# Will this change to a Trainium2 kernel pass its check?

The kernel runs 3 model parts in a row (opt, t5dec, granited) on the 8 cores of one Trainium2 chip. It is written with Tile and Bass and kept as a source tree under src/, which a build step joins into one file. The check builds it, runs it in the instruction-level simulator with the race detector on, and compares the outputs with a reference. The source before the change passes.

## The change

~~~diff
--- a/src/common/vectors.py
+++ b/src/common/vectors.py
@@ -1,10 +1,10 @@
 from src.common.consts import boot, const
 from src.common.kit import BF16, F32, G, J, P
 class ByFeature:
-    def __init__(self, kit, vectors):
-        self.kit, self.count = kit, {name: v.shape[0] for name, v in vectors.items()}
+    def __init__(self, kit, name, vectors, ring):
+        self.kit, self.name, self.count = kit, name, {name: v.shape[0] for name, v in vectors.items()}
         self.rows = J * sum(self.count.values())
-        self.raw = kit.arena.tile("row", [self.rows, 4 * P], BF16, 1)
+        self.raw = kit.arena.place(f"raw_{name}", kit.arena.plan[ring][0], [self.rows, 4 * P], BF16)
         at = 0
         for name, v in vectors.items():
             n = J * self.count[name]
@@ -16,7 +16,7 @@
         cols = self.raw[:].rearrange("n (p g) -> n g p", g=G)
         for g in range(G):
             kit.nc.tensor.transpose(ps[:, g * rows : (g + 1) * rows], cols[:, g, :], kit.ident[:rows, :rows])
-        out = const(kit, "v_features", [P, rows // J, J * G], F32)
+        out = const(kit, f"v_{self.name}", [P, rows // J, J * G], F32)
         kit.nc.vector.tensor_copy(out=out[:].rearrange("p n (j g) -> p (n j) g", g=G), in_=ps[:, : G * rows].rearrange("p (g n) -> p n g", g=G))
         at, parts = 0, {}
         for name, n in self.count.items():
--- a/src/opt/chain.py
+++ b/src/opt/chain.py
@@ -8,15 +8,17 @@
 from src.opt.config import CHUNKS, EPS, LAYERS, SCALE
 class Opt:
     def __init__(self, kit):
-        self.kit, self.xs, self.v, self.done, self.result = kit, None, None, Counter(), {}
+        self.kit, self.xs, self.v, self.done, self.result = kit, None, {}, Counter(), {}
         self.stage = Counter()
         self.hids = Permits(2)
     def own_tokens(self):
-        yield from self.kit.stream.need("optxown")
-        yield lambda: self.done[0, "projected"] > 0
+        yield from self.kit.stream.need("optown")
         self.xs = intake.own_tokens(self.kit)
     def take_vectors(self, v):
-        kit, self.v = self.kit, v
+        kit = self.kit
+        self.v |= v
+        if "b_q" not in v:
+            return
         b = const(kit, "o_bq8", [P, LAYERS, 2], F32)
         kit.nc.vector.tensor_scalar(out=b[:], in0=v["b_q"], scalar1=SCALE, scalar2=None, op0=ALU.mult)
         v["b_q"] = b
@@ -32,7 +34,6 @@
         return (yield from residual.share(self.kit, CHUNK, h, c))
     def added(self, c, l, step, bias, m, name):
         kit, tiles = self.kit, range(m.shape[1])
-        yield lambda: self.xs is not None
         new = residual.own(kit, CHUNK, 2 * c + step)
         residual.add_bias(kit, CHUNK, self.xs[c], self.v[bias][:, l, :], new)
         reads = [m, *kit.stream.tiles[name]]
@@ -42,10 +43,11 @@
     def chain(self, c):
         kit, s, done = self.kit, self.kit.stream, self.done
         for l in range(LAYERS):
-            if l:
+            if l or c:
+                yield lambda: self.xs is not None
                 h = yield from self.normed(c, l, "g_a", "b_a")
             else:
-                h = yield from intake.normed(kit, c, lambda: self.v and (self.v["g_a"][:, 0, :], self.v["b_a"][:, 0, :]))
+                h = yield from intake.normed(kit, lambda: (self.v["g_a"][:, 0, :], self.v["b_a"][:, 0, :]))
             yield lambda: l == 0 or done[l - 1, "attended"] == CHUNKS
             if c == 0:
                 self.cache = attention.Cache(kit)
--- a/src/opt/intake.py
+++ b/src/opt/intake.py
@@ -5,25 +5,19 @@
 from src.common.weave import Soon
 from src.opt.config import CHUNKS, EPS
 OWN = CHUNKS * CHUNK.n
-STAGED = [("row", 0), ("t_ck", 0), ("t_cv", 0)]
-def rows(kit, c):
-    ring, k = STAGED[c]
-    tile = kit.arena.place(f"x_rows{c}", kit.arena.plan[ring][k], [P, D], BF16)
-    src = kit.ins["opt_x"][c * P : (c + 1) * P, :]
-    kit.stream.fill(tile, [(tile[:, a : a + D // 2], src[:, a : a + D // 2]) for a in (0, D // 2)])
+WARM = 36
+def first_rows(kit):
+    tile = kit.arena.place("x_rows", kit.arena.plan["t_ck"][0], [P, D], BF16)
+    kit.stream.fill(tile, [(tile[:, a : a + D // 2], kit.ins["opt_x"][:P, a : a + D // 2]) for a in (0, D // 2)])
     return tile
 def own_rows(kit):
     raw = kit.arena.place("x_raw", kit.arena.plan["o_hid"][0], [OWN, D], BF16)
     x, pid = kit.ins["opt_x"], kit.nc.sync.partition_id()
     spans = [(0, FIRST, 0), (FIRST, CHUNK.n - FIRST, CORES * FIRST)] + [(c * CHUNK.n, CHUNK.n, c * P) for c in (1, 2)]
-    for at, own, first in spans:
-        kit.nc.sync.dma_start(out=raw[at : at + own, :], in_=x[bass.ds(pid * own + first, own), :])
+    kit.stream.fill(raw, [(raw[at : at + own, :], x[bass.ds(pid * own + first, own), :]) for at, own, first in spans])
     return raw
-def plan(kit, *names):
-    for n in names:
-        kit.stream.plan(f"optx{n}", 0, lambda n=n: own_rows(kit) if n == "own" else rows(kit, n))
 def own_tokens(kit):
-    raw, ps, out = kit.stream.get("optxown"), kit.arena.turn(), []
+    raw, ps, out = kit.stream.get("optown"), kit.arena.turn(), []
     for k, cols in enumerate(by_feature(raw[:])):
         kit.flip(ps[:, k * OWN : (k + 1) * OWN], cols)
     turned = ps[:, : 16 * OWN].rearrange("p (k c i) -> p c k i", c=CHUNKS, i=CHUNK.n)
@@ -32,20 +26,24 @@
         kit.nc.vector.tensor_copy(out=CHUNK.grid(x[:]), in_=turned[:, c])
         out.append(x)
     return out
-def normed(kit, c, gain_bias):
-    nc, out = kit.nc, kit.boxes.full(c)
-    yield from kit.stream.need(f"optx{c}")
-    x = kit.stream.get(f"optx{c}")
+def warm(kit):
+    acc = kit.arena.acc()
+    for n in range(WARM):
+        kit.nc.tensor.matmul(acc[:, :P], lhsT=kit.ident[:], rhs=kit.ident[:], start=True, stop=True)
+def normed(kit, gain_bias):
+    nc, out = kit.nc, kit.boxes.full(0)
+    yield from kit.stream.need("optx")
+    x = kit.stream.get("optx")
     norm.rows(kit, x[:], EPS)
     yield Soon(5.5)
-    yield lambda: gain_bias() is not None
+    warm(kit)
     gain, bias = gain_bias()
-    order, cols, slots = kit.ident if c else kit.order_0, by_feature(x[:]), CHUNK.slots(out)
+    cols, slots = by_feature(x[:]), CHUNK.slots(out)
     for first in range(0, len(cols), 4):
         acc, tiles = kit.arena.acc(), range(first, first + 4)
         parts = [acc[:, (k - first) * P : (k - first + 1) * P] for k in tiles]
         for k, part in zip(tiles, parts):
-            kit.mm(part, cols[k], order[:])
+            kit.mm(part, cols[k], kit.order_0[:])
         for k, part in zip(tiles, parts):
             g, b = gain[:, k : k + 1], bias[:, k : k + 1]
             if first % 8:
--- a/src/opt/weights.py
+++ b/src/opt/weights.py
@@ -1,17 +1,18 @@
 from src.common import vectors
 from src.common.kit import G, J, P
-def features(kit):
-    return {n: kit.ins["opt_" + n] for n in ("g_a", "b_a", "b_o", "g_m", "b_m", "b_down")}
+FIRST_VECTORS = ("g_a", "b_a")
+def features(kit, first):
+    return {n: kit.ins["opt_" + n] for n in (FIRST_VECTORS if first else ("b_o", "g_m", "b_m", "b_down"))}
 def biases(kit):
-    i = kit.ins
-    rows = [i["opt_" + n].rearrange("l (a p) -> (l a) p", p=P) for n in ("b_q", "b_k", "b_v")]
-    parts = [vectors.interleaved(kit, "b_up", i["opt_b_up"]), vectors.transposed(kit, "b_qkv", rows)]
-    yield [next(p) for p in parts]
-    up, cols = [next(p) for p in parts]
-    v = {"b_up": up}
-    for n, name in enumerate(("b_q", "b_k", "b_v")):
-        v[name] = cols[:, 4 * n : 4 * n + 4].rearrange("p (l a) -> p l a", a=2)
-    yield v
+    rows = [kit.ins["opt_" + n].rearrange("l (a p) -> (l a) p", p=P) for n in ("b_q", "b_k", "b_v")]
+    part = vectors.transposed(kit, "b_qkv", rows)
+    yield next(part)
+    cols = next(part)
+    yield {n: cols[:, 4 * a : 4 * a + 4].rearrange("p (l a) -> p l a", a=2) for a, n in enumerate(("b_q", "b_k", "b_v"))}
+def hidden_biases(kit):
+    part = vectors.interleaved(kit, "b_up", kit.ins["opt_b_up"])
+    yield next(part)
+    yield {"b_up": next(part)}
 def by_feature(w):
     return w.rearrange("(j p g) n -> p j (g n)", j=J, g=G)
 def square(kit, w):
--- a/src/schedule.py
+++ b/src/schedule.py
@@ -37,7 +37,7 @@
     def __init__(self, kit):
         self.kit = kit
         consts.identity(kit)
-        self.features = ByFeature(kit, opt_weights.features(kit) | t5_weights.features(kit))
+        self.features = ByFeature(kit, "first", opt_weights.features(kit, True), "x_out")
         self.biases = opt_weights.biases(kit)
         next(self.biases)
         consts.make(kit)
@@ -46,12 +46,10 @@
         self.loads()
     def loads(self):
         kit = self.kit
-        intake.plan(kit, 0)
-        opt_weights.plan_attention(kit, 0, "vk")
-        intake.plan(kit, "own", 1)
-        opt_weights.plan_attention(kit, 0, "q")
-        intake.plan(kit, 2)
-        opt_weights.plan_attention(kit, 0, "o")
+        kit.stream.plan("optx", 0, lambda: intake.first_rows(kit))
+        opt_weights.plan_attention(kit, 0, "v")
+        kit.stream.plan("optown", 0, lambda: intake.own_rows(kit))
+        opt_weights.plan_attention(kit, 0, "kqo")
         opt_weights.plan_up(kit, 0)
         kit.stream.plan("slower", 0, kit.stream.slower)
         t5_weights.plan_source_weights(kit)
@@ -73,13 +71,19 @@
         for c in (1, 2):
             w.add(lambda c=c: CHUNKS + self.opt.stage[c], self.opt.chain(c))
         w.add(LATE, self.turn_vectors())
-        w.add(LATE, self.opt.own_tokens())
+        w.add(CHUNKS - 1, self.opt.own_tokens())
         w.add(LATE, self.outputs())
         w.run()
     def turn_vectors(self):
-        self.vectors = self.features.turn()
-        yield
-        self.opt.take_vectors(self.vectors | next(self.biases))
+        kit = self.kit
+        yield 1.9
+        self.opt.take_vectors(self.features.turn() | next(self.biases))
+        features = ByFeature(kit, "features", opt_weights.features(kit, False) | t5_weights.features(kit), "x_out")
+        biases = opt_weights.hidden_biases(kit)
+        next(biases)
+        yield 12.0
+        self.vectors = features.turn()
+        self.opt.take_vectors(self.vectors | next(biases))
     def prepare(self):
         kit = self.kit
         yield lambda: self.opt.done[0, "projected"] == 3
~~~

## Review

No result has been printed yet; the change itself moves vector staging, token intake and bias loading. In which order does the schedule build the vectors, constants, stream plans and chains before the change?

~~~text
$ cat -n src/schedule.py | sed -n '1,80p'
1	from contextlib import ExitStack
2	from concourse import mybir
3	from src.common import collect, consts
4	from src.common.arena import Arena
5	from src.common.exchange import Exchange
6	from src.common.groups import CHUNK, FIRST
7	from src.common.kit import CORES, TABLES, P, Kit
8	from src.common.mailbox import Mailboxes
9	from src.common.pipeline import Pipeline
10	from src.common.stream import Stream
11	from src.common.vectors import ByFeature
12	from src.common.weave import Permits, Weaver
13	from src.granited import weights as granite_weights
14	from src.granited.layer import Granite
15	from src.layout import plan
16	from src.opt import intake
17	from src.opt import weights as opt_weights
18	from src.opt.chain import Opt
19	from src.t5dec import weights as t5_weights
20	from src.t5dec.layer import Layer as T5
21	SENDS = 60
22	E = mybir.EngineType
23	BY_HAND = {E.PE, E.Activation, E.DVE, E.Pool}
24	LOADS, CRITICAL, CHUNKS, SOURCE, KEYS, LATE = 0, 1, 10, 15, 16, 20
25	def run(tc, ins, outs):
26	    kit = Kit(tc, ins, outs)
27	    with ExitStack() as stack:
28	        kit.arena = Arena(kit, stack, plan())
29	        kit.boxes = Mailboxes(kit)
30	        kit.exchange = Exchange(kit, stack, kit.boxes.all, SENDS)
31	        kit.weaver, kit.stream, kit.pipeline = Weaver(kit), Stream(kit), Pipeline(kit)
32	        kit.rows, kit.scores = Permits(len(kit.arena.plan["row"])), Permits(2)
33	        stack.enter_context(tc.manual_schedule(engines=BY_HAND))
34	        kit.nc.scalar.preload_act_table_set(TABLES)
35	        Program(kit).run()
36	class Program:
37	    def __init__(self, kit):
38	        self.kit = kit
39	        consts.identity(kit)
40	        self.features = ByFeature(kit, opt_weights.features(kit) | t5_weights.features(kit))
41	        self.biases = opt_weights.biases(kit)
42	        next(self.biases)
43	        consts.make(kit)
44	        consts.masks(kit)
45	        self.opt = Opt(kit)
46	        self.loads()
47	    def loads(self):
48	        kit = self.kit
49	        intake.plan(kit, 0)
50	        opt_weights.plan_attention(kit, 0, "vk")
51	        intake.plan(kit, "own", 1)
52	        opt_weights.plan_attention(kit, 0, "q")
53	        intake.plan(kit, 2)
54	        opt_weights.plan_attention(kit, 0, "o")
55	        opt_weights.plan_up(kit, 0)
56	        kit.stream.plan("slower", 0, kit.stream.slower)
57	        t5_weights.plan_source_weights(kit)
58	        t5_weights.plan_source(kit, 0)
59	        opt_weights.plan_down(kit, 0)
60	        opt_weights.plan_attention(kit, 1, "vkqo")
61	        t5_weights.plan_source(kit, 1)
62	        opt_weights.plan_up(kit, 1)
63	        opt_weights.plan_down(kit, 1)
64	        for q in (2, 3):
65	            t5_weights.plan_source(kit, q)
66	        t5_weights.plan_layer(kit)
67	        granite_weights.plan(kit)
68	    def run(self):
69	        kit, w = self.kit, self.kit.weaver
70	        w.add(LOADS, kit.stream.loader())
71	        w.add(CRITICAL, self.critical())
72	        w.add(SOURCE, self.prepare())
73	        for c in (1, 2):
74	            w.add(lambda c=c: CHUNKS + self.opt.stage[c], self.opt.chain(c))
75	        w.add(LATE, self.turn_vectors())
76	        w.add(LATE, self.opt.own_tokens())
77	        w.add(LATE, self.outputs())
78	        w.run()
79	    def turn_vectors(self):
80	        self.vectors = self.features.turn()
~~~

Earlier lines of src/schedule.py stopped at line 80, inside turn_vectors. What do prepare, critical and outputs wait for, and which code after the chains reads the vectors attribute?

~~~text
$ cat -n src/schedule.py | sed -n '79,129p'
79	    def turn_vectors(self):
80	        self.vectors = self.features.turn()
81	        yield
82	        self.opt.take_vectors(self.vectors | next(self.biases))
83	    def prepare(self):
84	        kit = self.kit
85	        yield lambda: self.opt.done[0, "projected"] == 3
86	        self.t5 = T5(kit, self.vectors)
87	        kit.weaver.add(LATE, self.late_constants())
88	        yield
89	        yield from self.t5.mem.task()
90	    def late_constants(self):
91	        yield 60.0
92	        granite = Granite(self.kit, self.vectors["granite"][:, 0, :])
93	        yield 20.0
94	        granite.make()
95	        self.granite = granite
96	        self.kit.weaver.add(KEYS, self.granite.keys())
97	    def critical(self):
98	        kit, opt = self.kit, self.opt
99	        yield from opt.chain(0)
100	        self.x0 = collect.rounded(kit, CHUNK, opt.result[0], 0)
101	        x = yield from self.t5.task(self.x0, self.leave_attention)
102	        self.x1 = collect.rounded(kit, CHUNK, x, 1)
103	        yield lambda: self.late is not None
104	        kit.stream.extend(kit.arena.plan["w_rest"])
105	        kit.weaver.add(KEYS, self.t5_rows())
106	        yield from self.granite.task(CHUNK.grid(self.x1[:])[:, :, :FIRST], kit.outs[2][:, :])
107	    def leave_attention(self):
108	        assert self.opt.done[1, "attended"] == 3
109	        self.kit.stream.extend(self.kit.arena.plan["w_attention"])
110	    def spans(self, y, box):
111	        n = CORES * FIRST
112	        return [(0, FIRST, y[:n, :], box[:n, :]), (FIRST, CHUNK.n - FIRST, y[n:P, :], box[n:, :])]
113	    def t5_rows(self):
114	        box = self.kit.boxes.out_tiles[1]
115	        yield from collect.send(self.kit, CHUNK, self.x1, self.spans(self.kit.outs[1], box), lambda: self.granite.layer == 0)
116	        yield 8.0
117	        self.granite.own(box[: CORES * FIRST, :])
118	    late = granite = None
119	    def outputs(self):
120	        kit, opt, box, y0 = self.kit, self.opt, self.kit.boxes, self.kit.outs[0]
121	        yield lambda: 0 in opt.result
122	        yield from collect.send(kit, CHUNK, self.x0, self.spans(y0, box.out_tiles[0]))
123	        yield lambda: len(opt.result) == 3
124	        self.late = [collect.rounded(kit, CHUNK, opt.result[c], 1 + c) for c in (1, 2)]
125	        for c in (1, 2):
126	            span = (0, CHUNK.n, y0[c * P : (c + 1) * P, :], box.rows_tiles[c][:])
127	            used, lulls = kit.exchange.used, kit.lulls
128	            lull = lambda: kit.exchange.used > used + 2 and kit.lulls > lulls
129	            yield from collect.send(kit, CHUNK, self.late[c - 1], [span], lull, lambda: kit.exchange.arrived)
~~~

The schedule lines showed the loader and chains added to the weaver in one order. How does the weaver treat a yielded number, a yielded lambda, Soon, and the priorities given to add?

~~~text
$ cat -n src/common/weave.py | sed -n '1,40p'
1	class Soon(float):
2	    pass
3	class Task:
4	    def __init__(self, gen, rank):
5	        self.gen, self.rank, self.ready, self.cond, self.soon = gen, rank, 0.0, None, False
6	    def runnable(self):
7	        return self.cond is None or self.cond()
8	class Weaver:
9	    def __init__(self, kit):
10	        self.kit, self.now, self.tasks = kit, 0.0, []
11	    def add(self, rank, gen):
12	        task = Task(gen, rank if callable(rank) else lambda: rank)
13	        task.ready = self.now
14	        self.tasks.append(task)
15	    def pick(self):
16	        able = [t for t in self.tasks if t.runnable()]
17	        assert able, f"at {self.now:.0f} us every task waits for another"
18	        self.now = max(self.now, min(t.ready for t in able))
19	        return min((t for t in able if t.ready <= self.now), key=lambda t: (not t.soon, t.rank()))
20	    def run(self):
21	        while self.tasks:
22	            task = self.pick()
23	            before = self.kit.pe
24	            try:
25	                item = next(task.gen)
26	            except StopIteration:
27	                self.tasks.remove(task)
28	                item = None
29	            self.now += self.kit.pe - before
30	            task.soon = isinstance(item, Soon)
31	            task.cond, task.ready = (item, self.now) if callable(item) else (None, self.now + (item or 0.0))
32	class Permits:
33	    def __init__(self, n):
34	        self.open = list(range(n))
35	    def free(self):
36	        return bool(self.open)
37	    def take(self):
38	        return self.open.pop(0)
39	    def give(self, k):
40	        self.open.append(k)
~~~

What does the Opt chain read from the vectors, when, and what guards the reads of xs and of v before the change?

~~~text
$ cat -n src/opt/chain.py | sed -n '1,74p'
1	from collections import Counter
2	from src.common import norm, residual
3	from src.common.consts import const
4	from src.common.groups import CHUNK
5	from src.common.kit import ALU, BF16, F32, P
6	from src.common.weave import Permits
7	from src.opt import attention, ffn, intake, weights
8	from src.opt.config import CHUNKS, EPS, LAYERS, SCALE
9	class Opt:
10	    def __init__(self, kit):
11	        self.kit, self.xs, self.v, self.done, self.result = kit, None, None, Counter(), {}
12	        self.stage = Counter()
13	        self.hids = Permits(2)
14	    def own_tokens(self):
15	        yield from self.kit.stream.need("optxown")
16	        yield lambda: self.done[0, "projected"] > 0
17	        self.xs = intake.own_tokens(self.kit)
18	    def take_vectors(self, v):
19	        kit, self.v = self.kit, v
20	        b = const(kit, "o_bq8", [P, LAYERS, 2], F32)
21	        kit.nc.vector.tensor_scalar(out=b[:], in0=v["b_q"], scalar1=SCALE, scalar2=None, op0=ALU.mult)
22	        v["b_q"] = b
23	    def passed(self, l, *names):
24	        for n in names:
25	            self.done[l, n] += 1
26	            if self.done[l, n] == CHUNKS:
27	                self.kit.stream.free(f"opt{l}{n}")
28	    def normed(self, c, l, gain, bias):
29	        h = self.kit.arena.tile("h_own", [P, CHUNK.width], BF16, c)
30	        pair = lambda: (self.v[gain][:, l, :], self.v[bias][:, l, :])
31	        yield from norm.layer_norm(self.kit, CHUNK, self.xs[c][:], pair, EPS, h[:], c)
32	        return (yield from residual.share(self.kit, CHUNK, h, c))
33	    def added(self, c, l, step, bias, m, name):
34	        kit, tiles = self.kit, range(m.shape[1])
35	        yield lambda: self.xs is not None
36	        new = residual.own(kit, CHUNK, 2 * c + step)
37	        residual.add_bias(kit, CHUNK, self.xs[c], self.v[bias][:, l, :], new)
38	        reads = [m, *kit.stream.tiles[name]]
39	        rows = yield from residual.send_sums(kit, CHUNK, [m[:, a, :] for a in tiles], kit.stream.get(name), reads, c)
40	        self.stage[c] += 1
41	        self.xs[c] = residual.fold(kit, CHUNK, rows, new, new)
42	    def chain(self, c):
43	        kit, s, done = self.kit, self.kit.stream, self.done
44	        for l in range(LAYERS):
45	            if l:
46	                h = yield from self.normed(c, l, "g_a", "b_a")
47	            else:
48	                h = yield from intake.normed(kit, c, lambda: self.v and (self.v["g_a"][:, 0, :], self.v["b_a"][:, 0, :]))
49	            yield lambda: l == 0 or done[l - 1, "attended"] == CHUNKS
50	            if c == 0:
51	                self.cache = attention.Cache(kit)
52	            names = [f"opt{l}{n}" for n in "qkv"]
53	            yield from s.need(*names)
54	            bias = {n: self.v[n][:, l, :] for n in ("b_q", "b_k", "b_v")}
55	            q = yield from attention.project(kit, h, c, [s.get(n) for n in names], bias, self.cache)
56	            done[l, "projected"] += 1
57	            self.passed(l, *"qkv")
58	            yield lambda: done[l, "projected"] > c
59	            mix = yield from attention.mix(kit, q, c, self.cache)
60	            done[l, "attended"] += 1
61	            yield from s.need(f"opt{l}o")
62	            yield from self.added(c, l, 1, "b_o", mix, f"opt{l}o")
63	            self.passed(l, "o")
64	            h = yield from self.normed(c, l, "g_m", "b_m")
65	            yield from s.need(f"opt{l}up")
66	            yield self.hids.free
67	            slot = self.hids.take()
68	            hid = yield from ffn.hidden(kit, h, s.get(f"opt{l}up"), self.v["b_up"][:, l, :], slot)
69	            self.passed(l, "up")
70	            yield from s.need(f"opt{l}down")
71	            yield from self.added(c, l, 0, "b_down", hid, f"opt{l}down")
72	            self.hids.give(slot)
73	            self.passed(l, "down")
74	        self.result[c] = self.xs[c]
~~~

The chain lines 9 to 22 showed that the old take_vectors stored v itself, so the assignment of the scaled b_q was visible through self.v. Hazards named: shared bytes of x_out; missing v keys; and self.v |= v in take_vectors, after which v["b_q"] = b changes another dict. How does attention.project apply the bias of q and SCALE?

~~~text
$ cat -n src/opt/attention.py | sed -n '1,41p'
1	from src.common.attend import attend
2	from src.common.groups import CHUNK
3	from src.common.kit import ACT, ALU, BF16, P
4	from src.common.project import feature_major
5	from src.opt.config import COLS, SCALE
6	class Cache:
7	    def __init__(self, kit):
8	        self.k = kit.arena.tile("o_k", [P, 2, 384], BF16)
9	        self.v = kit.arena.tile("o_v", [P, 3, COLS], BF16)
10	def project(kit, h, c, w, bias, cache):
11	    nc, arena = kit.nc, kit.arena
12	    slots = CHUNK.slots(h)
13	    q = arena.tile("q", [P, 2, P], BF16, c)
14	    vt = arena.tile("o_vt", [P, 2, P], BF16, c)
15	    for name, mat in zip("vkq", (w[2], w[1], w[0])):
16	        acc = arena.acc()
17	        parts = [acc[:, a * P : (a + 1) * P] for a in range(2)]
18	        for a, part in enumerate(parts):
19	            feature_major(kit, CHUNK.tokens(part), mat, a * P, slots)
20	        for a, part in enumerate(parts):
21	            b = bias["b_" + name][:, a : a + 1]
22	            if name == "v":
23	                nc.vector.tensor_scalar(out=vt[:, a, :], in0=part, scalar1=b, scalar2=None, op0=ALU.add)
24	            else:
25	                out, scale = (q[:, a, :], SCALE) if name == "q" else (cache.k[:, a, c * P : (c + 1) * P], 1.0)
26	                nc.scalar.activation(out=out, in_=part, func=ACT.Identity, scale=scale, bias=b)
27	        yield
28	    tp = arena.turn()
29	    for a in range(2):
30	        kit.flip(tp[:, a * P : (a + 1) * P], vt[:, a, :])
31	    kit.evac(cache.v[:, c, :], tp[:, :COLS])
32	    yield 0.5
33	    return q
34	def mix(kit, q, c, cache):
35	    out = kit.arena.tile("mix", [P, 2, P], BF16, c)
36	    value = lambda j, head: cache.v[:, j, 64 * head : 64 * head + 64]
37	    yield kit.scores.free
38	    permit = kit.scores.take()
39	    yield from attend(kit, permit, q, cache.k, value, c + 1, kit.causal if c else kit.causal_0, out)
40	    kit.scores.give(permit)
41	    return out
~~~

Both raw tiles of the change are now placed at x_out, whose other users were not printed. Which lines of src name x_out, t_ck, t_cv, o_hid, b_q, SCALE or place tiles directly?

~~~text
$ grep -rnE 'x_out|t_ck|t_cv|o_hid|b_q|SCALE|\.place\(|"row"|boot\(' src
src/schedule.py:32:        kit.rows, kit.scores = Permits(len(kit.arena.plan["row"])), Permits(2)
src/common/norm.py:24:    squares = arena.place("n_squares", arena.plan["n_sq"][0], [P, D], BF16)
src/common/arena.py:20:        return self.place(f"{ring}{k}", offsets[k], shape, dtype)
src/common/mailbox.py:3:BOXES = [("box_rows", 4096, 3), ("box_full", 4096, 3), ("box_hidden", 2048, 1), ("box_out", 4096, 2)]
src/common/mailbox.py:10:        self.out_tiles = [tile("box_out", 2048) for _ in range(2)]
src/common/stream.py:50:        self.tiles[self.name].append(self.kit.arena.place(f"w{k}", self.offsets[k], [P, SLOT], BF16))
src/common/consts.py:12:    return arena.place(name, units[at], shape, dtype)
src/common/consts.py:13:def boot(kit, width=P, dtype=F32, rows=P):
src/common/consts.py:17:    ones = kit.ones = boot(kit)
src/common/consts.py:33:    wide = boot(kit, grp.n)
src/common/consts.py:49:    zeros, plain = boot(kit), boot(kit)
src/common/consts.py:54:    token, mixed, own = boot(kit), boot(kit), boot(kit, 1)
src/common/vectors.py:7:        self.raw = kit.arena.tile("row", [self.rows, 4 * P], BF16, 1)
src/common/vectors.py:29:    raw = boot(kit, n * m, BF16)
src/common/vectors.py:38:    raw = boot(kit, P, BF16)
src/common/collect.py:3:    x16 = kit.arena.tile("x_out", [P, grp.width], BF16, k)
src/common/collect.py:10:    rows = arena.tile("row", [grp.n, 2048], BF16, slot)
src/common/residual.py:10:    y = arena.tile("row", [grp.total, 2048], BF16, k)
src/t5dec/self_attention.py:5:from src.t5dec.config import COLS, SCALE
src/t5dec/self_attention.py:15:            kit.nc.scalar.activation(out=out, in_=part, func=ACT.Copy, scale=SCALE)
src/t5dec/config.py:2:SCALE = 0.125
src/t5dec/plan.py:2:    ("t_ck", 4096, 1),
src/t5dec/plan.py:3:    ("t_cv", 4096, 1),
src/t5dec/memory.py:7:        self.k = kit.arena.tile("t_ck", [P, 2, CORES * P], BF16)
src/t5dec/memory.py:8:        self.v = kit.arena.tile("t_cv", [P, CORES, COLS], BF16)
src/t5dec/memory.py:37:                mem = kit.arena.tile("row", [P, KT, P], BF16, slot)
src/t5dec/cross_attention.py:7:from src.t5dec.config import COLS, SCALE, SOURCE
src/t5dec/cross_attention.py:16:    kit.nc.scalar.activation(out=q[:], in_=part, func=ACT.Copy, scale=SCALE)
src/layout.py:10:    ("row", 4 * KB, 2),
src/layout.py:11:    ("x_out", KB // 2, 4),
src/opt/chain.py:8:from src.opt.config import CHUNKS, EPS, LAYERS, SCALE
src/opt/chain.py:21:        kit.nc.vector.tensor_scalar(out=b[:], in0=v["b_q"], scalar1=SCALE, scalar2=None, op0=ALU.mult)
src/opt/chain.py:22:        v["b_q"] = b
src/opt/chain.py:54:            bias = {n: self.v[n][:, l, :] for n in ("b_q", "b_k", "b_v")}
src/opt/intake.py:8:STAGED = [("row", 0), ("t_ck", 0), ("t_cv", 0)]
src/opt/intake.py:11:    tile = kit.arena.place(f"x_rows{c}", kit.arena.plan[ring][k], [P, D], BF16)
src/opt/intake.py:16:    raw = kit.arena.place("x_raw", kit.arena.plan["o_hid"][0], [OWN, D], BF16)
src/opt/config.py:4:SCALE = 0.125
src/opt/plan.py:11:    ("o_hid", 2048, 2),
src/opt/attention.py:5:from src.opt.config import COLS, SCALE
(55 lines in all)
~~~

The chain lines showed residual.share after layer_norm, which chains 1 and 2 now use in layer 0 as well. What do share, own, add_bias and send_sums do and how do they use the mailboxes?

~~~text
$ cat -n src/common/residual.py | sed -n '1,36p'
1	from src.common.exchange import ROWS
2	from src.common.kit import ALU, BF16, F32, P, by_feature
3	from src.common.weave import Soon
4	SCATTER = 11.0
5	GATHER = 14.0
6	def send_sums(kit, grp, m, w, reads, c=0):
7	    arena = kit.arena
8	    yield kit.rows.free
9	    k = kit.rows.take()
10	    y = arena.tile("row", [grp.total, 2048], BF16, k)
11	    for n in range(4):
12	        cols = slice(n * 512, (n + 1) * 512)
13	        kit.pipeline.bank([(a, b[:, cols]) for a, b in zip(m, w)], y[:, cols], y, reads)
14	        if n < 3:
15	            yield Soon(0.0)
16	    rows = kit.boxes.rows(c)
17	    kit.exchange.scatter(rows, y[:], ROWS)
18	    kit.rows.give(k)
19	    yield Soon(SCATTER)
20	    return rows
21	def share(kit, grp, h, c=0):
22	    full = kit.boxes.full(c)
23	    kit.exchange.gather(full, h[:])
24	    yield GATHER
25	    return full
26	def fold(kit, grp, rows, x, new):
27	    ps = kit.arena.acc()
28	    for a, cols in enumerate(by_feature(rows)):
29	        kit.mm(ps[:, a * grp.n : (a + 1) * grp.n], cols, kit.pick[:])
30	    kit.nc.vector.tensor_tensor(out=new[:], in0=ps[:, : grp.width], in1=x[:], op=ALU.add)
31	    return new
32	def own(kit, grp, k):
33	    return kit.arena.tile(f"x_own_{grp.name}", [P, grp.width], F32, k)
34	def add_bias(kit, grp, x, bias, out):
35	    kit.nc.vector.tensor_tensor(out=grp.grid(out[:]), in0=grp.grid(x[:]), in1=grp.over_i(bias), op=ALU.add)
36	    return out
~~~

The attention line 26 applies scale to the product alone and adds bias afterwards, so b_q must arrive scaled. Layer 0 now also gathers through kit.exchange for chains 1 and 2. How does Exchange count its sends, and does its SENDS of 60 bound them?

~~~text
$ cat -n src/common/exchange.py | sed -n '1,22p'
1	from concourse import mybir
2	from src.common.kit import CORES
3	GROUP = [list(range(CORES))]
4	TO_SLOTS = "R p f -> S p R f"
5	ROWS = "R (S i) f -> S (R i) f"
6	AFTER = mybir.DependencyInfo(mybir.DependencyClass.Sync, mybir.DependencyReason.DATA)
7	class Exchange:
8	    def __init__(self, kit, stack, boxes, sends):
9	        self.kit, self.used, self.arrived = kit, 0, None
10	        self.cc = stack.enter_context(kit.tc.collective(replica_groups=GROUP, shared_outs=boxes, sems=sends))
11	    def send(self, out, mine, after=None, **pattern):
12	        sem = self.cc.sems[self.used]
13	        self.used += 1
14	        inc = self.cc.remote_dma_broadcast_einops(out, mine, remote_sem=sem, **pattern)
15	        if after is not None:
16	            self.kit.tc.add_manual_dep(self.cc.last_trigger.ins, after.ins.name, AFTER, reason="the mailbox's last reader")
17	        self.arrived = self.cc.wait_inc(sem, inc, acquire=[out])
18	        return self.arrived
19	    def gather(self, out, mine, pattern=TO_SLOTS, after=None):
20	        return self.send(out, mine, after, repeat=pattern)
21	    def scatter(self, out, mine, pattern=ROWS):
22	        return self.send(out, mine, rearrange=pattern)
~~~

Chain line 54 showed a reader of the vector dict, attention lines 21 and 26 the use of the biases taken from it, and o_bq8 is created once in take_vectors. Which lines of src mention b_q, self.v or take_vectors?

~~~text
$ grep -rnE 'b_q|\.vectors|\.v\[|take_vectors|LAYERS =|self\.v\b' src
src/schedule.py:11:from src.common.vectors import ByFeature
src/schedule.py:80:        self.vectors = self.features.turn()
src/schedule.py:82:        self.opt.take_vectors(self.vectors | next(self.biases))
src/schedule.py:86:        self.t5 = T5(kit, self.vectors)
src/schedule.py:92:        granite = Granite(self.kit, self.vectors["granite"][:, 0, :])
src/t5dec/memory.py:8:        self.v = kit.arena.tile("t_cv", [P, CORES, COLS], BF16)
src/t5dec/memory.py:27:        kit.evac(self.v[:, b, :], acc[:, :COLS])
src/t5dec/cross_attention.py:37:            kit.mm(mixed, mem.v[:, j, 64 * h : 64 * h + 64], turned[:, j, :], j == 0, j == SOURCE - 1)
src/opt/chain.py:11:        self.kit, self.xs, self.v, self.done, self.result = kit, None, None, Counter(), {}
src/opt/chain.py:18:    def take_vectors(self, v):
src/opt/chain.py:19:        kit, self.v = self.kit, v
src/opt/chain.py:21:        kit.nc.vector.tensor_scalar(out=b[:], in0=v["b_q"], scalar1=SCALE, scalar2=None, op0=ALU.mult)
src/opt/chain.py:22:        v["b_q"] = b
src/opt/chain.py:30:        pair = lambda: (self.v[gain][:, l, :], self.v[bias][:, l, :])
src/opt/chain.py:37:        residual.add_bias(kit, CHUNK, self.xs[c], self.v[bias][:, l, :], new)
src/opt/chain.py:48:                h = yield from intake.normed(kit, c, lambda: self.v and (self.v["g_a"][:, 0, :], self.v["b_a"][:, 0, :]))
src/opt/chain.py:54:            bias = {n: self.v[n][:, l, :] for n in ("b_q", "b_k", "b_v")}
src/opt/chain.py:68:            hid = yield from ffn.hidden(kit, h, s.get(f"opt{l}up"), self.v["b_up"][:, l, :], slot)
src/opt/config.py:1:LAYERS = 2
src/opt/attention.py:9:        self.v = kit.arena.tile("o_v", [P, 3, COLS], BF16)
src/opt/attention.py:31:    kit.evac(cache.v[:, c, :], tp[:, :COLS])
src/opt/attention.py:36:    value = lambda j, head: cache.v[:, j, 64 * head : 64 * head + 64]
src/opt/weights.py:7:    rows = [i["opt_" + n].rearrange("l (a p) -> (l a) p", p=P) for n in ("b_q", "b_k", "b_v")]
src/opt/weights.py:8:    parts = [vectors.interleaved(kit, "b_up", i["opt_b_up"]), vectors.transposed(kit, "b_qkv", rows)]
src/opt/weights.py:12:    for n, name in enumerate(("b_q", "b_k", "b_v")):
src/granited/config.py:1:LAYERS = 3
src/shards.py:6:    "opt_b_q": (None, ALL),
~~~

The exchange uses cc.sems[self.used] of SENDS 60. Which calls send, so that the two added gathers can be counted against it?

~~~text
$ grep -rnE 'send_sums|share\(|exchange\.|collect\.send|\.gather\(|\.scatter\(|\.sends?\(|LAYERS|CHUNKS =' src
src/schedule.py:115:        yield from collect.send(self.kit, CHUNK, self.x1, self.spans(self.kit.outs[1], box), lambda: self.granite.layer == 0)
src/schedule.py:122:        yield from collect.send(kit, CHUNK, self.x0, self.spans(y0, box.out_tiles[0]))
src/schedule.py:127:            used, lulls = kit.exchange.used, kit.lulls
src/schedule.py:128:            lull = lambda: kit.exchange.used > used + 2 and kit.lulls > lulls
src/schedule.py:129:            yield from collect.send(kit, CHUNK, self.late[c - 1], [span], lull, lambda: kit.exchange.arrived)
src/common/collect.py:23:        kit.exchange.gather(box, rows[first : first + n, :], "R i f -> S (R i) f", after and after())
src/common/exchange.py:20:        return self.send(out, mine, after, repeat=pattern)
src/common/exchange.py:22:        return self.send(out, mine, rearrange=pattern)
src/common/residual.py:6:def send_sums(kit, grp, m, w, reads, c=0):
src/common/residual.py:17:    kit.exchange.scatter(rows, y[:], ROWS)
src/common/residual.py:21:def share(kit, grp, h, c=0):
src/common/residual.py:23:    kit.exchange.gather(full, h[:])
src/t5dec/layer.py:15:        return (yield from residual.share(self.kit, CHUNK, h))
src/t5dec/layer.py:20:        rows = yield from residual.send_sums(self.kit, CHUNK, [m[:, a, :] for a in range(len(w))], w, reads)
src/opt/chain.py:8:from src.opt.config import CHUNKS, EPS, LAYERS, SCALE
src/opt/chain.py:20:        b = const(kit, "o_bq8", [P, LAYERS, 2], F32)
src/opt/chain.py:32:        return (yield from residual.share(self.kit, CHUNK, h, c))
src/opt/chain.py:39:        rows = yield from residual.send_sums(kit, CHUNK, [m[:, a, :] for a in tiles], kit.stream.get(name), reads, c)
src/opt/chain.py:44:        for l in range(LAYERS):
src/opt/config.py:1:LAYERS = 2
src/opt/config.py:2:CHUNKS = 3
src/granited/config.py:1:LAYERS = 3
src/granited/layer.py:5:from src.granited.config import B, HT, LAYERS
src/granited/layer.py:17:        for l in range(LAYERS):
src/granited/layer.py:34:        self.arrived = self.kit.exchange.gather(box, mine)
src/granited/layer.py:36:    def share(self):
src/granited/layer.py:72:        return (yield from self.share())
src/granited/layer.py:91:        if l < LAYERS - 1:
src/granited/layer.py:93:            return (yield from self.share())
src/granited/layer.py:96:        for l in range(LAYERS):
src/granited/weights.py:3:from src.granited.config import LAYERS
src/granited/weights.py:49:    for l in range(LAYERS):
src/granited/residual.py:53:    kit.exchange.gather(rows, mine[:], "R b f -> S b (R f)")
~~~

The src grep listed the senders, with Granite sending at src/granited/layer.py line 34 and residual.py line 53. How many sends does the Granite layer loop make, so that the 60 semaphores can be compared with the total after two gathers are added?

~~~text
$ cat -n src/granited/layer.py | sed -n '28,101p'
28	        self.kit.nc.vector.tensor_copy(out=mine[:].rearrange("p (k i) -> p k i", i=FIRST), in_=x16)
29	        full = self.kit.boxes.entry()
30	        self.entered = 0
31	        yield from self.exchange(full, mine[:], 1.0)
32	        return full.rearrange("p r (k i) -> p k r i", i=4)
33	    def exchange(self, box, mine, behind):
34	        self.arrived = self.kit.exchange.gather(box, mine)
35	        yield GATHER + behind
36	    def share(self):
37	        full = self.kit.boxes.residual()
38	        yield from self.exchange(full, self.mine[:], 0.7)
39	        return full.rearrange("p r (m b) -> p (r m) b", m=2)
40	    def own(self, rows):
41	        self.mine = residual.own_part(self.kit, rows)
42	    def attend(self, l, full):
43	        kit, c, s = self.kit, self.c, self.kit.stream
44	        self.layer = l
45	        kit.lulls += 1
46	        gain = self.g["g_a"][:, l, :] if l else self.first_gain
47	        yield from s.need(f"g{l}q", f"g{l}kv")
48	        xg, rstd = residual.normed(kit, c, full, gain)
49	        q, k = yield from attention.project(kit, c, xg, rstd, s.get(f"g{l}q"), s.get(f"g{l}kv"))
50	        s.free(f"g{l}q", f"g{l}kv")
51	        yield lambda: l in self.turned
52	        prob = kit.arena.tile("g_prob", [P, 2, P + B], BF16)
53	        kt = s.get(f"g{l}kt")[:].rearrange("p (b t) -> p b t", b=B)
54	        yield kit.scores.free
55	        permit = kit.scores.take()
56	        softmax.rows(kit, attention.scores(kit, permit, c, q, k, kt), prob[:], "g_stat")
57	        kit.scores.give(permit)
58	        s.free(f"g{l}kt")
59	        yield 1.9
60	        yield from s.need(f"g{l}v")
61	        m = yield from attention.mix(kit, c, prob, s.get(f"g{l}v"))
62	        s.free(f"g{l}v")
63	        mixes = kit.boxes.mixes()
64	        yield from self.exchange(mixes, m[:], 0.0)
65	        return mixes.rearrange("p r (t b) -> p (r t) b", b=B)
66	    def project(self, l, mixes):
67	        s = self.kit.stream
68	        yield from s.need(f"g{l}o")
69	        yield lambda: self.mine is not None
70	        self.mine = residual.add(self.kit, self.mine, s.get(f"g{l}o"), [mixes[:, k, :] for k in range(16)])
71	        s.free(f"g{l}o")
72	        return (yield from self.share())
73	    def feed(self, l, full):
74	        kit, s = self.kit, self.kit.stream
75	        names = [f"g{l}w_{n}{h}" for n in ("gate", "up") for h in range(2)]
76	        yield from s.need(*names)
77	        xg, rstd = residual.normed(kit, self.c, full, self.g["g_m"][:, l, :])
78	        parts = [s.get(n) for n in names]
79	        hid = ffn.hidden(kit, xg, rstd, parts[0] + parts[1], parts[2] + parts[3])
80	        s.free(*names)
81	        hids = kit.boxes.hidden()
82	        yield from self.exchange(hids, hid[:].rearrange("p m b -> p (m b)"), 0.7)
83	        return hids.rearrange("p r (m b) -> p (r m) b", b=B)
84	    def down(self, l, hids):
85	        s = self.kit.stream
86	        names = [f"g{l}w_down{h}" for h in range(2)]
87	        yield from s.need(*names)
88	        w = s.get(names[0]) + s.get(names[1])
89	        self.mine = residual.add(self.kit, self.mine, w, [hids[:, k, :] for k in range(CORES * HT)])
90	        s.free(*names)
91	        if l < LAYERS - 1:
92	            self.entered = l + 1
93	            return (yield from self.share())
94	    def task(self, x16, out):
95	        full = yield from self.enter(x16)
96	        for l in range(LAYERS):
97	            mixes = yield from self.attend(l, full)
98	            full = yield from self.project(l, mixes)
99	            hids = yield from self.feed(l, full)
100	            full = yield from self.down(l, hids)
101	        residual.finish(self.kit, self.mine, out)
~~~

The src grep listed share at line 15 and send_sums at line 20 of src/t5dec/layer.py, without their callers. How many sends does the T5 layer make, and where does it take the vectors?

~~~text
$ cat -n src/t5dec/layer.py | sed -n '1,50p'
1	from src.common import norm, residual
2	from src.common.groups import CHUNK
3	from src.common.kit import BF16, P
4	from src.t5dec import cross_attention, ffn, self_attention
5	from src.t5dec.config import EPS, HT
6	from src.t5dec.memory import Memory
7	class Layer:
8	    def __init__(self, kit, vectors):
9	        self.kit = kit
10	        self.g = {n: vectors["t5" + n][:, 0, :] for n in ("g_a", "g_c", "g_m")}
11	        self.mem = Memory(kit)
12	    def normed(self, gain):
13	        h = self.kit.arena.tile("h_own", [P, CHUNK.width], BF16, 0)
14	        yield from norm.rms_norm(self.kit, CHUNK, self.x[:], self.g[gain], EPS, h[:], 0)
15	        return (yield from residual.share(self.kit, CHUNK, h))
16	    def added(self, m, *names):
17	        s = self.kit.stream
18	        w = [view for n in names for view in s.get(n)]
19	        reads = [m, *(t for n in names for t in s.tiles[n])]
20	        rows = yield from residual.send_sums(self.kit, CHUNK, [m[:, a, :] for a in range(len(w))], w, reads)
21	        residual.fold(self.kit, CHUNK, rows, self.x, self.x)
22	    def task(self, x16, attended):
23	        kit, s = self.kit, self.kit.stream
24	        self.x = residual.own(kit, CHUNK, 1)
25	        kit.nc.vector.tensor_copy(out=self.x[:], in_=x16[:])
26	        h = yield from self.normed("g_a")
27	        names = ["t5w_q", "t5w_k", "t5w_v"]
28	        yield from s.need(*names)
29	        mix = yield from self_attention.mix(kit, h, [s.get(n) for n in names])
30	        s.free(*names)
31	        yield from s.need("t5w_o")
32	        yield from self.added(mix, "t5w_o")
33	        s.free("t5w_o")
34	        h = yield from self.normed("g_c")
35	        yield lambda: self.mem.ready
36	        yield from s.need("t5w_cq")
37	        kit.lulls += 1
38	        mix = yield from cross_attention.mix(kit, h, s.get("t5w_cq"), self.mem)
39	        yield from s.need("t5w_co")
40	        yield from self.added(mix, "t5w_co")
41	        s.free("t5w_cq", "t5w_co")
42	        attended()
43	        h = yield from self.normed("g_m")
44	        kit.lulls += 1
45	        hid = yield from ffn.hidden(kit, h)
46	        downs = [f"t5d{m}" for m in range(0, HT, 2)]
47	        yield from s.need(*downs)
48	        yield from self.added(hid, *downs)
49	        s.free(*downs)
50	        return self.x
~~~

The T5 lines show three gathers and three scatters; when the vectors are first used is only partly shown: the Layer constructor takes them. With 23 Opt, 6 T5, 6 output and 12 Granite sends, plus line 53 of granited/residual.py, the 60 semaphores suffice. Does the unscaled b_q decide the check?

## Verdict

1. The change splits the vectors into two loads, moves raw rows to x_out, gathers layer 0 for chunks 1 and 2, and fills x_raw through the stream.
2. Memory: the raw rows take 4*128*2 = 1024 bytes, two x_out slots, which collect.rounded uses once results exist. x_raw keeps its place. Tile likely orders these overlaps; the pool code was not read.
3. Order: turn_vectors becomes ready at 1.9 and about 13.9; the first gather of chunks 1 and 2 holds them 14.0, so b_o likely exists in time for these two chunks. This estimate stays partly open.
4. Sends: 23 + 6 + 6 + 12, plus granited/residual.py line 53, stay below 60.
5. Values: take_vectors formerly stored v itself, so v["b_q"] = b (chain.py line 22) reached self.v. Now self.v |= v copies the entries first, and the later assignment changes only the argument. The second call returns early. Chain line 54 therefore reads the unscaled b_q.
6. attention.py line 26 computes SCALE * product + bias with SCALE 0.125, so the query bias is eight times too large, in both layers. This weighs most: likely wrong values, unless the inputs' b_q is negligible, which was not seen.

Forecast: wrong values.

## The check

~~~text
tile_stack_opt_t5dec_granited.py: 44 modules, 1741 lines
Relative error of output 0 in the simulator: 3.975e-01
Relative error of output 1 in the simulator: 4.608e-01
Relative error of output 2 in the simulator: 4.504e-01
E   AssertionError: relative error 3.975047e-01 > 2e-2 in output 0
E   assert 0.3975046700572181 < 0.02
1 failed
~~~

## Finding the cause

The check answered with relative errors of 0.40, 0.46 and 0.45 in the three outputs and no race or bad read, as the unscaled b_q would likely give. How do the lines of take_vectors in the changed src/opt/chain.py now read, for an exact patch?

~~~text
$ cat -n src/opt/chain.py | sed -n '9,45p'
9	class Opt:
10	    def __init__(self, kit):
11	        self.kit, self.xs, self.v, self.done, self.result = kit, None, {}, Counter(), {}
12	        self.stage = Counter()
13	        self.hids = Permits(2)
14	    def own_tokens(self):
15	        yield from self.kit.stream.need("optown")
16	        self.xs = intake.own_tokens(self.kit)
17	    def take_vectors(self, v):
18	        kit = self.kit
19	        self.v |= v
20	        if "b_q" not in v:
21	            return
22	        b = const(kit, "o_bq8", [P, LAYERS, 2], F32)
23	        kit.nc.vector.tensor_scalar(out=b[:], in0=v["b_q"], scalar1=SCALE, scalar2=None, op0=ALU.mult)
24	        v["b_q"] = b
25	    def passed(self, l, *names):
26	        for n in names:
27	            self.done[l, n] += 1
28	            if self.done[l, n] == CHUNKS:
29	                self.kit.stream.free(f"opt{l}{n}")
30	    def normed(self, c, l, gain, bias):
31	        h = self.kit.arena.tile("h_own", [P, CHUNK.width], BF16, c)
32	        pair = lambda: (self.v[gain][:, l, :], self.v[bias][:, l, :])
33	        yield from norm.layer_norm(self.kit, CHUNK, self.xs[c][:], pair, EPS, h[:], c)
34	        return (yield from residual.share(self.kit, CHUNK, h, c))
35	    def added(self, c, l, step, bias, m, name):
36	        kit, tiles = self.kit, range(m.shape[1])
37	        new = residual.own(kit, CHUNK, 2 * c + step)
38	        residual.add_bias(kit, CHUNK, self.xs[c], self.v[bias][:, l, :], new)
39	        reads = [m, *kit.stream.tiles[name]]
40	        rows = yield from residual.send_sums(kit, CHUNK, [m[:, a, :] for a in tiles], kit.stream.get(name), reads, c)
41	        self.stage[c] += 1
42	        self.xs[c] = residual.fold(kit, CHUNK, rows, new, new)
43	    def chain(self, c):
44	        kit, s, done = self.kit, self.kit.stream, self.done
45	        for l in range(LAYERS):
~~~

The lines answered that line 19 of src/opt/chain.py merges v into self.v before line 24 stores the scaled tile, and that line 24 writes to the argument v. The patch stores the tile in self.v. Does this alone bring all three outputs back under the limit?

The check names a relative error of 0.3975 in output 0, with no race and no bad read. In src/opt/chain.py, line 19 of the change, self.v |= v, copies the entries into the dict of Opt; line 23 then scales b_q by SCALE into o_bq8, and line 24 puts that tile into the argument v, which Opt does not keep. Before the change self.v was v itself, so the assignment was visible. The chain takes its biases from self.v, so it takes the unscaled b_q, and attention.project computes SCALE * product + bias, with SCALE 0.125: the query bias is eight times too large in both layers. The T5 and Granite stages likely inherit the error through x0 and x1.

~~~diff
--- a/src/opt/chain.py
+++ b/src/opt/chain.py
@@ -21,7 +21,7 @@
             return
         b = const(kit, "o_bq8", [P, LAYERS, 2], F32)
         kit.nc.vector.tensor_scalar(out=b[:], in0=v["b_q"], scalar1=SCALE, scalar2=None, op0=ALU.mult)
-        v["b_q"] = b
+        self.v["b_q"] = b
     def passed(self, l, *names):
         for n in names:
             self.done[l, n] += 1
~~~

The kernel likely builds and passes with the three relative errors below 2e-2, because the query bias is again scaled by 0.125 before attention.project adds it, while loads, waits and placements stay as the change left them. If an error remains, another value is wrong as well.

~~~text
tile_stack_opt_t5dec_granited.py: 44 modules, 1741 lines
Relative error of output 0 in the simulator: 5.028e-03
Relative error of output 1 in the simulator: 6.655e-03
Relative error of output 2 in the simulator: 7.549e-03
1 passed
~~~

## Why

In src/opt/chain.py the changed take_vectors merges its argument with self.v |= v, then scales b_q by SCALE into o_bq8 and stores that tile with v["b_q"] = b. The merge had already copied the unscaled entry, so the later assignment did not reach self.v, from which the chain takes its biases. In src/opt/attention.py, project applies SCALE, 0.125, to the product and adds the bias afterwards, so the query bias came out eight times too large. The changed kernel failed with a relative error of 3.975e-01 in output 0; changing only that assignment to self.v["b_q"] = b gave 5.028e-03 and a pass, which isolates the cause. In these versions, the kernel passed where the scaled b_q reached the dict that the chain reads, and failed where it went into another dict after the merge.

Read before the verdict: src/schedule.py:1-80, src/schedule.py:79-129, src/common/weave.py:1-40, src/opt/chain.py:1-74, src/opt/attention.py:1-41, src/common/residual.py:1-36, src/common/exchange.py:1-22, src/granited/layer.py:28-101, src/t5dec/layer.py:1-50.
